# Will this change to a Trainium2 kernel pass its check?

The kernel runs 3 model parts in a row (electra, cnx2, lstm) on the 8 cores of one Trainium2 chip. It is written with Tile and Bass and kept as a source tree under src/, which a build step joins into one file. The check builds it, runs it in the instruction-level simulator with the race detector on, and compares the outputs with a reference. The source before the change passes.

## The change

~~~diff
--- a/src/cnx2/layer.py
+++ b/src/cnx2/layer.py
@@ -1,11 +1,13 @@
 from src.cnx2 import conv, ffn, finish, prepare, response
 from src.common.exchange import Mail
 from src.common.pe import spin
-def run(env, s, loads):
+def run(env, s, loads, work):
     h_mail, y_mail = ([Mail(env, f"c_{n}{h}", renew=h == 1) for h in range(2)] for n in "hy")
     z_mail = Mail(env, "c_z", renew=True)
-    def load(mail):
-        env.stream.issue(s, loads.pop(0), gate=(mail.sent, mail.sent.n))
+    def pause(i, mail):
+        env.stream.issue(s, loads[i], gate=(mail.sent, mail.sent.n))
+        if i in work:
+            work[i](((1, 0), (1, 1), (0, 1)))
     s.meet(env.nc.scalar, env.nc.vector)
     for b in range(2):
         conv.norm(env, s, conv.conv(env, s, b, lambda k: k % 4 if b == 0 else k))
@@ -16,13 +18,13 @@
         prepare.fold_up(env, s, b)
         if b == 0:
             prepare.diagonals(env, s, 1, 0, 3)
-        load(h_mail[1])
+        pause(3 * b, h_mail[1])
         spin(env, s, (1, 0), 3)
         s.need(env.nc.tensor, f"c_wup{b}")
         spin(env, s, (1, 0), 2)
         ffn.up(env, s, b)
         response.share(env, s, b, z_mail)
-        load(z_mail)
+        pause(3 * b + 1, z_mail)
         spin(env, s, (3, 0), 2)
         s.need(env.nc.tensor, "c_gs")
         spin(env, s, (3, 0), 2)
@@ -30,7 +32,7 @@
             prepare.diagonals(env, s, 1, 3, 5)
         response.scale(env, s)
         ffn.down(env, s, b, y_mail)
-        load(y_mail[1])
+        pause(3 * b + 2, y_mail[1])
         if b == 0:
             prepare.diagonals(env, s, 1, 5, 7)
         spin(env, s, (3, 1), 3)
--- a/src/lstm/layer.py
+++ b/src/lstm/layer.py
@@ -4,7 +4,7 @@
 from src.common.pe import spin
 from src.electra import leave
 from src.lstm import prepare, rows
-from src.lstm.config import SLOTS, STEPS, TILES
+from src.lstm.config import STEPS, TILES
 from src.lstm.post import Post
 from src.lstm.recur import Recurrence
 Act = mybir.ActivationFunctionType
@@ -18,7 +18,7 @@
 RESIDUAL = {1: 0, 2: 1, 7: 2, 9: 3}
 STORES = {6: "e_y0all", 7: "l_y1r"}
 QUARTERS = {2: 1, 3: 1, 4: 1, 5: 1}
-SPINS = {0: 2, 1: 2, 3: 1, 4: 1, 5: 4, 7: 1}
+SPINS = {0: 4, 1: 3, 2: 1, 3: 3, 4: 2, 5: 3, 7: 3, 9: 2}
 def run(env, s, loads):
     mails = {n: Mail(env, f"l_{n}") for n in ("x0", "x1", "p0", "p1", "p2", "p3", "o0", "o1", "o2", "o3")}
     posts = [Post(env, s, g, steps, mails[f"x{g % 2}"], mails[f"p{g}"], mails[f"o{g}"], g == 3) for g, steps in enumerate(TILES)]
@@ -48,14 +48,14 @@
 def step(env, s, rec, posts, i, y0):
     nc = env.nc
     if i == 0:
-        env.stream.hold(nc.tensor, "l_bin", "l_win", "l_wback")
-        s.need(nc.tensor, "l_start")
+        env.stream.hold(nc.tensor, "l_bin", "l_wback")
+        s.need(nc.tensor, "l_start", "l_win")
         rec.bias(0)
         rec.gates_h(0, stop=False)
         s.need(nc.tensor, "y1t_first0")
-        rec.gates_x(0, (0, 1, 2, 6, 7, 8))
+        rec.gates_x(0, range(0, 3))
         s.need(nc.tensor, "y1t_first1")
-        rec.ready = s.pe(rec.gates_x(0, (3, 4, 5, 9, 10, 11), stop=True))
+        rec.ready = s.pe(rec.gates_x(0, range(3, 6), stop=True))
         s.need(nc.tensor, "y1t")
     else:
         rec.gates_h(i)
@@ -65,25 +65,23 @@
     rec.cell(i)
     if i + 1 < STEPS:
         rec.bias(i + 1)
-        rec.gates_x(i + 1, range(0, 5))
+        rec.gates_x(i + 1)
     else:
         stage(posts, "1.turn")
         spin(env, s, (0, 0), 1)
     rec.share(i)
     for _ in range(QUARTERS.get(i, 0)):
         y0.quarter(s)
-    if i + 1 < STEPS:
-        rec.gates_x(i + 1, range(5, SLOTS))
-    if i == 0:
+    if i == 1:
         prepare.mlp_columns(env, s)
-    if i == 1:
+    if i == 2:
         prepare.mlp_bias(env, s)
     for name in PLAN.get(i, []):
         stage(posts, name)
-    if i in (1, 2):
-        prepare.mlp_gain(env, s, range(6) if i == 1 else range(6, 12))
     if i in (2, 3):
-        prepare.mlp_sums(env, s, range(6) if i == 2 else range(6, 12), (3, 0))
+        prepare.mlp_gain(env, s, range(6) if i == 2 else range(6, 12))
+    if i in (3, 4):
+        prepare.mlp_sums(env, s, range(6) if i == 3 else range(6, 12), (3, 0))
     if i in SPINS:
         spin(env, s, (1, 0), SPINS[i])
     if i < 3:
--- a/src/lstm/prepare.py
+++ b/src/lstm/prepare.py
@@ -2,7 +2,8 @@
 from concourse.alu_op_type import AluOpType as Op
 from src.common import columns, fold
 from src.common.arena import BF16
-from src.lstm.config import BATCH, MID, SLOTS, V, weight_slot
+from src.cnx2.config import PAD
+from src.lstm.config import BATCH, MID, SLOTS, UNITS, V, XK, weight_slot
 Act = mybir.ActivationFunctionType
 def initial_rows(env, s):
     nc, a = env.nc, env.arena
@@ -26,6 +27,23 @@
     s.note("l_start", (s.dve, last))
     s.done(s.pe, m, "l_h0p")
     s.done(s.dve, last, "l_c0")
+def join(env, s, g, banks):
+    nc, a, w = env.nc, env.arena, env.arena["l_win"]
+    env.stream.hold(nc.tensor, "l_win", first=2 * g + 2)
+    for c, bank in enumerate(banks):
+        ps = s.take(bank)[:, PAD:PAD + 2 * UNITS].rearrange("p (k u) -> p k u", k=2)
+        for h in range(2):
+            mm = nc.tensor.matmul(ps, lhsT=a["ident"][:], rhs=w[:, XK * h + 2 * c:XK * h + 2 * c + 2, g, :], start=h == 0, stop=h == 1)
+        m, out = s.pe(mm), w[:, 2 * c:2 * c + 2, g, :]
+        if c == 1:
+            s.pe.hold(nc.scalar, m)
+            s.give(bank, s.act, s.act(nc.scalar.activation(out, ps, Act.Copy)))
+        else:
+            s.pe.hold(nc.vector, m)
+            s.give(bank, s.dve, s.dve(nc.vector.tensor_copy(out=out, in_=ps)))
+    s.note("l_win", (s.dve, s.dve.n), (s.act, s.act.n))
+    s.done(s.dve, s.dve.n, "l_win")
+    s.done(s.act, s.act.n, "l_win")
 def mlp_columns(env, s):
     nc, a = env.nc, env.arena
     env.stream.hold(nc.vector, "l_stage")
--- a/src/lstm/recur.py
+++ b/src/lstm/recur.py
@@ -22,9 +22,9 @@
         a = self.env.arena
         self.s.take((0, i % 2))
         return self.gates(i, lambda c: a["ones"][0:1, 0:BATCH], lambda c: a["l_bin"][:], [0], start=True)
-    def gates_x(self, i, slots, stop=False):
+    def gates_x(self, i, slots=range(XK), stop=False):
         a = self.env.arena
-        return self.gates(i, lambda c: a["y1t"][:, c % XK, BATCH * i:BATCH * i + BATCH], lambda c: a["l_win"][:, c, :, :], slots, stop=stop)
+        return self.gates(i, lambda c: a["y1t"][:, c, BATCH * i:BATCH * i + BATCH], lambda c: a["l_win"][:, c, :, :], slots, stop=stop)
     def gates_h(self, i, stop=True):
         a, nc = self.env.arena, self.env.nc
         if i in self.arrived:
--- a/src/schedule.py
+++ b/src/schedule.py
@@ -8,6 +8,7 @@
 from src.electra import loads as eloads
 from src.lstm import layer as lstm
 from src.lstm import loads as lloads
+from src.lstm import prepare as lprepare
 from src.lstm import rows as lrows
 def start(env, s):
     nc, groups = env.nc, env.stream.issue_groups
@@ -30,11 +31,11 @@
         wo, up, md = mlp[0:8], mlp[8:16], mlp[16:22]
         electra.run(env, s, cloads.small(env, 0) + w_in[0:1],
                     lambda: w0[0:1] + thin("sp", 0, 18) + lloads.initial(env),
-                    lambda i: ((lloads.state(env), cloads.small(env, 1)), (thin("pool", 18, 28),))[i])
-        pauses = [w0[1:] + thin("sp", 28, 32), w1[0:1] + w_in[1:3] + up[0:2], w1[1:] + w_in[3:5], w_in[5:7] + up[2:3],
-                  w_in[7:8] + up[3:8] + lloads.mlp_small(env), []]
-        cnx2.run(env, s, pauses)
-        posts = lstm.run(env, s, [wo[0:4], wo[4:8], md[0:2], md[2:4], md[4:6]])
+                    lambda i: ((lloads.state(env), cloads.small(env, 1)), ())[i])
+        pauses = [w0[1:] + thin("sp", 18, 21), w1[0:1] + w_in[1:3] + thin("sp", 21, 23), w1[1:] + w_in[3:5] + thin("sp", 23, 25),
+                  w_in[5:7] + thin("sp", 25, 28), w_in[7:8] + thin("sp", 28, 32) + wo + lloads.mlp_small(env), []]
+        cnx2.run(env, s, pauses, {p: lambda banks, g=g: lprepare.join(env, s, g, banks) for g, p in enumerate((2, 3, 4, 5))})
+        posts = lstm.run(env, s, [up[0:3], up[3:6], up[6:8], md[0:2], md[2:4], md[4:6]])
         banks = [b[:] for b in env.arena.banks]
         for line in (s.pe, s.act, s.dve):
             s.done(line, line.n, *banks)
~~~

## Review

The change folds both halves of the LSTM input weights in a new function join, drops half of the gates_x slots, and moves loads between pauses. What does src/schedule.py issue, and in which order, before the change?

~~~text
$ cat -n src/schedule.py | sed -n '1,60p'
1	from src.cnx2 import layer as cnx2
2	from src.cnx2 import loads as cloads
3	from src.common import columns, constants, exchange
4	from src.common.lines import section
5	from src.common.map import place
6	from src.electra import layer as electra
7	from src.electra import leave
8	from src.electra import loads as eloads
9	from src.lstm import layer as lstm
10	from src.lstm import loads as lloads
11	from src.lstm import rows as lrows
12	def start(env, s):
13	    nc, groups = env.nc, env.stream.issue_groups
14	    x, small = eloads.first(env)
15	    env.stream.issue(s, x)
16	    env.read_core_index("sp")
17	    groups(s, nc.scalar, small[0:2], small[2:3], small[3:])
18	    constants.build(env, s, 3072)
19	    exchange.hello(env, s)
20	    env.read_core_index("pool")
21	    groups(s, nc.gpsimd, eloads.residual(env), eloads.rows(env), columns.loads(env, "e_stage", eloads.vectors(env)))
22	def run(env):
23	    place(env.arena)
24	    constants.identity(env)
25	    with section(env, "main") as s:
26	        start(env, s)
27	        thin = lambda queue, a, b: lloads.w_back(env, queue)[a:b]
28	        w0, w1 = (cloads.weights(env, b) for b in range(2))
29	        w_in, mlp = lloads.w_in(env), lloads.mlp(env)
30	        wo, up, md = mlp[0:8], mlp[8:16], mlp[16:22]
31	        electra.run(env, s, cloads.small(env, 0) + w_in[0:1],
32	                    lambda: w0[0:1] + thin("sp", 0, 18) + lloads.initial(env),
33	                    lambda i: ((lloads.state(env), cloads.small(env, 1)), (thin("pool", 18, 28),))[i])
34	        pauses = [w0[1:] + thin("sp", 28, 32), w1[0:1] + w_in[1:3] + up[0:2], w1[1:] + w_in[3:5], w_in[5:7] + up[2:3],
35	                  w_in[7:8] + up[3:8] + lloads.mlp_small(env), []]
36	        cnx2.run(env, s, pauses)
37	        posts = lstm.run(env, s, [wo[0:4], wo[4:8], md[0:2], md[2:4], md[4:6]])
38	        banks = [b[:] for b in env.arena.banks]
39	        for line in (s.pe, s.act, s.dve):
40	            s.done(line, line.n, *banks)
41	    leave.store(env)
42	    lrows.store(env)
43	    for p in posts:
44	        p.store()
~~~

The lines gave the order: electra.run, then cnx2.run with six pauses, then lstm.run with five lists; w_in goes out in pieces 0:1, 1:3, 3:5, 5:7, 7:8. What memory does each piece of w_in, mlp and w_back use in src/lstm/loads.py?

~~~text
$ cat -n src/lstm/loads.py | sed -n '1,70p'
1	from concourse import bass
2	from src.common.stream import Load
3	from src.lstm.config import BATCH, CT, SLOTS, UNITS, V
4	def state(env):
5	    a, ins, u0 = env.arena, env.ins, env.pid["pool"] * UNITS
6	    return [Load("l_h0", a["l_h0"][:], ins["lstm_h0"]),
7	            *[Load("l_c0", a["l_c0"][BATCH * j:BATCH * j + BATCH, :], ins["lstm_c0"][:, bass.ds(u0 + V * j, V)]) for j in range(CT)]]
8	def initial(env):
9	    a, ins = env.arena, env.ins
10	    b_in = ins["lstm_b_in"].rearrange("(g u) -> g u", g=4)[:, bass.ds(env.pid["sp"] * UNITS, UNITS)]
11	    return [Load("l_bin", a["l_bin"][:], b_in.unsqueeze(0)), *[Load(f"l_{k}", a[f"l_{k}"][:], ins[f"lstm_{n}"].unsqueeze(0)) for k, n in (("bo", "b_o"), ("bmd", "b_mdown"))]]
12	def w_in(env):
13	    src = env.ins["lstm_w_in"].rearrange("(k p) (g u) -> p k g u", p=128, g=4)[:, :, :, bass.ds(env.pid["sp"] * UNITS, UNITS)]
14	    return [Load("l_win", env.arena["l_win"][:, 6 * h:6 * h + 6, g, :], src[:, 6 * h:6 * h + 6, g, :]) for g in range(4) for h in range(2)]
15	def w_back(env, queue="sp"):
16	    src = env.ins["lstm_w_back"].rearrange("(r s q) (g u) -> r g q s u", r=8, s=SLOTS, q=16, g=4)[:, :, :, :, bass.ds(env.pid[queue] * UNITS, UNITS)]
17	    return [Load("l_wback", env.arena["l_wback"][r:128:8, :, g, :], src[r, g]) for g in range(4) for r in range(8)]
18	def mlp_small(env):
19	    a, ins = env.arena, env.ins
20	    out = [Load("l_stage", a["l_stage"][SLOTS * i:SLOTS * i + SLOTS, :].rearrange("n (r q) -> n r q", r=8), ins[f"lstm_{n}"].rearrange("(r n q) -> n r q", r=8, n=SLOTS))
21	           for i, n in enumerate(("g_m", "b_m"))]
22	    out.append(Load("l_stage", a["l_stage"][2 * SLOTS:2 * SLOTS + 3, :], ins["lstm_b_mup"].rearrange("(n c) -> n c", c=128)))
23	    return out
24	def mlp(env):
25	    a, ins = env.arena, env.ins
26	    wo = ins["lstm_w_o"].rearrange("(r s q) c -> r q s c", r=8, s=SLOTS, q=16)
27	    out = [Load("l_wo", a["l_wo"][r:128:8, :, :], wo[r]) for r in range(8)]
28	    up = ins["lstm_w_mup"].rearrange("(r s q) c -> r q s c", r=8, s=SLOTS, q=16)
29	    out += [Load("l_wmup", a["l_wmup"][r:128:8, :, :], up[r]) for r in range(8)]
30	    down = ins["lstm_w_mdown"].rearrange("(m p) c -> p m c", p=128)
31	    return out + [Load("l_wmdown", a["l_wmdown"][:, :, 256 * n:256 * n + 256], down[:, :, 256 * n:256 * n + 256]) for n in range(6)]
~~~

In src/lstm/loads.py, w_in writes l_win by g (outer) and half h of six slots, w_back writes l_wback by rows r, and mlp gives eight l_wo, eight l_wmup, six l_wmdown loads. How do issue, gate, hold and first count in src/common/stream.py?

~~~text
$ cat -n src/common/stream.py | sed -n '1,40p'
1	RING = 16
2	LOADED = 16
3	class Load:
4	    def __init__(self, name, dst, src):
5	        self.name, self.dst, self.src = name, dst, src
6	class Stream:
7	    def __init__(self, env):
8	        self.env, self.at, self.own, self.here = env, 0, 0, {}
9	        self.ring = [env.tc.alloc_semaphore(f"load{i}") for i in range(RING)]
10	    def issue(self, s, loads, gate=None):
11	        eng = self.env.nc.sync
12	        if gate and loads:
13	            gate[0].hold(eng, gate[1])
14	        for load in loads:
15	            slot, turn = self.at % RING, self.at // RING
16	            self.at += 1
17	            if turn:
18	                eng.wait_ge(self.ring[slot], LOADED * turn)
19	            self.start(s, eng, load, self.ring[slot], LOADED * (turn + 1))
20	    def issue_groups(self, s, eng, *groups):
21	        for group in groups:
22	            self.own += 1
23	            sem = self.env.tc.alloc_semaphore(f"own{self.own}")
24	            for load in group:
25	                self.start(s, eng, load, sem, LOADED * len(group))
26	    def start(self, s, eng, load, sem, count):
27	        eng.dma_start(out=load.dst, in_=load.src).then_inc(sem, LOADED)
28	        self.here.setdefault(load.name, []).append((sem, count))
29	        s.done_at.setdefault((sem, count), []).append(self.env.arena[load.name][:])
30	    def ends(self):
31	        last = {}
32	        for marks in self.here.values():
33	            for sem, count in marks:
34	                last[sem.num] = (sem, max(count, last.get(sem.num, (sem, 0))[1]))
35	        return list(last.values())
36	    def hold(self, engine, *names, first=None):
37	        for name in names:
38	            last = {sem.num: (sem, count) for sem, count in self.here[name][:first]}
39	            for sem, count in last.values():
40	                engine.wait_ge(sem, count)
~~~

The schedule and load lines did not show how a line, take, give, need, note and done behave. How are they defined in src/common/lines.py?

~~~text
$ cat -n src/common/lines.py | sed -n '1,59p'
1	from contextlib import contextmanager
2	class Line:
3	    def __init__(self, tc, name, step=1, fresh=False):
4	        self.sem, self.step, self.n, self.name = tc.alloc_semaphore(name, fresh=fresh), step, 0, name
5	    def __call__(self, inst):
6	        inst.then_inc(self.sem, self.step)
7	        self.n += self.step
8	        return self.n
9	    def hold(self, engine, mark):
10	        engine.wait_ge(self.sem, mark)
11	class Section:
12	    def __init__(self, env, done):
13	        self.env, self.done_at, self.board, self.credit, self.settled = env, done, {}, {}, set()
14	        self.pe, self.act, self.dve, self.pool = env.lines
15	    def done(self, line, mark, *names):
16	        whole = [self.env.arena[n][:] if isinstance(n, str) else self.env.arena.pair_of(n) for n in names]
17	        self.done_at.setdefault((line.sem, mark), []).extend(whole)
18	    def settle(self, engine, *keep):
19	        last, kept = {}, {line.sem.num for line in (*self.env.lines, *keep)}
20	        for line in self.env.transfers:
21	            if line.n and line.sem.num not in kept:
22	                last[line.sem.num] = (line.sem, line.n)
23	                self.settled.add(line.sem.num)
24	        for sem, mark in self.env.stream.ends():
25	            last[sem.num] = (sem, mark)
26	        for sem, mark in last.values():
27	            engine.wait_ge(sem, mark)
28	        dropped = [self.done_at.pop(key) for key in list(self.done_at) if key[0].num in last]
29	        listed = {t.tensor.name for tensors in self.done_at.values() for t in tensors}
30	        bare = {t.tensor.name: t for tensors in dropped for t in tensors if t.tensor.name not in listed}
31	        self.done_at.setdefault((self.pe.sem, self.pe.n), []).extend(bare.values())
32	    def close_lines(self):
33	        for line in (*self.env.lines, *self.env.transfers):
34	            if line.n and line.sem.num not in self.settled:
35	                self.done_at.setdefault((line.sem, line.n), [])
36	    def note(self, name, *marks):
37	        self.board[name] = marks
38	    def need(self, engine, *names):
39	        for name in names:
40	            for line, mark in self.board[name]:
41	                line.hold(engine, mark)
42	    def meet(self, *engines):
43	        for engine in engines:
44	            for line in self.env.lines:
45	                line.hold(engine, line.n)
46	    def give(self, bank, line, mark):
47	        self.credit[bank] = (line, mark)
48	    def take(self, bank):
49	        if bank in self.credit:
50	            line, mark = self.credit.pop(bank)
51	            line.hold(self.env.nc.tensor, mark)
52	        return self.env.arena.banks[bank[0]][:, bank[1], :]
53	@contextmanager
54	def section(env, name):
55	    done = {}
56	    with env.tc.tile_critical(name=name, done=done):
57	        sec = Section(env, done)
58	        yield sec
59	        sec.close_lines()
~~~

The schedule and load lines did not show where l_win, l_wmup and l_wo lie. What offsets does src/common/map.py give?

~~~text
$ cat -n src/common/map.py | sed -n '1,19p'
1	from src.cnx2 import plan as cnx2
2	from src.common import constants
3	from src.common.arena import TOTAL, nbytes
4	from src.electra import plan as electra
5	from src.lstm import plan as lstm
6	def place(a):
7	    small = a.stack(0, constants.PLAN + cnx2.CONSTS + cnx2.SHARED + lstm.CONSTS)
8	    weights = a.stack(small, electra.WEIGHTS)
9	    assert a.stack(small, lstm.MLP + lstm.POST_ROWS) <= weights
10	    kept = a.stack(weights, electra.KEPT + cnx2.MAIL + cnx2.KEPT)
11	    state = a.stack(kept, lstm.STATE)
12	    a.stack(kept + nbytes(*lstm.STATE[0][1:]), lstm.LAST)
13	    a.stack(kept + sum(nbytes(*t[1:]) for t in lstm.STATE[0:3]) + 1024, electra.ROWS)
14	    bridge = a.stack(state, electra.CONSTS + electra.BRIDGE)
15	    work = max(a.stack(bridge, electra.FRONT), a.stack(bridge, electra.BACK), a.stack(state, cnx2.WORK))
16	    cweights = a.stack(work, cnx2.WEIGHTS)
17	    assert a.stack(work, lstm.POST) <= cweights
18	    end = a.stack(cweights, lstm.RECUR + lstm.STORED)
19	    assert end <= TOTAL
~~~

The earlier lines did not show the order of the CNX2 layer around the pauses. What runs before and after each load call in src/cnx2/layer.py?

~~~text
$ cat -n src/cnx2/layer.py | sed -n '1,44p'
1	from src.cnx2 import conv, ffn, finish, prepare, response
2	from src.common.exchange import Mail
3	from src.common.pe import spin
4	def run(env, s, loads):
5	    h_mail, y_mail = ([Mail(env, f"c_{n}{h}", renew=h == 1) for h in range(2)] for n in "hy")
6	    z_mail = Mail(env, "c_z", renew=True)
7	    def load(mail):
8	        env.stream.issue(s, loads.pop(0), gate=(mail.sent, mail.sent.n))
9	    s.meet(env.nc.scalar, env.nc.vector)
10	    for b in range(2):
11	        conv.norm(env, s, conv.conv(env, s, b, lambda k: k % 4 if b == 0 else k))
12	        conv.share(env, s, h_mail)
13	        if b == 0:
14	            finish.enter(env, s)
15	        finish.residual(env, s, b)
16	        prepare.fold_up(env, s, b)
17	        if b == 0:
18	            prepare.diagonals(env, s, 1, 0, 3)
19	        load(h_mail[1])
20	        spin(env, s, (1, 0), 3)
21	        s.need(env.nc.tensor, f"c_wup{b}")
22	        spin(env, s, (1, 0), 2)
23	        ffn.up(env, s, b)
24	        response.share(env, s, b, z_mail)
25	        load(z_mail)
26	        spin(env, s, (3, 0), 2)
27	        s.need(env.nc.tensor, "c_gs")
28	        spin(env, s, (3, 0), 2)
29	        if b == 0:
30	            prepare.diagonals(env, s, 1, 3, 5)
31	        response.scale(env, s)
32	        ffn.down(env, s, b, y_mail)
33	        load(y_mail[1])
34	        if b == 0:
35	            prepare.diagonals(env, s, 1, 5, 7)
36	        spin(env, s, (3, 1), 3)
37	        finish.add(env, s, b == 1)
38	    for h in range(2):
39	        s.need(env.nc.gpsimd, f"c_y1{h}")
40	        m = h_mail[h].send(env, env.arena["y1all"][:, h, :, :], env.arena["c_y1"][:, h, :], "repeat", "R p f -> S p R f")
41	        s.note(f"y1all{h}", (h_mail[h].arrived, m))
42	        h_mail[h].close(s, [f"c_hall{h}", "y1all"], [f"c_h{h}", "c_y1"])
43	        y_mail[h].close(s, ["c_recv"], ["c_send"])
44	    z_mail.close(s, ["c_sizes"], ["c_ssq"])
~~~

The earlier lines did not show the order inside the LSTM layer. What does src/lstm/layer.py load, hold and run at each step?

~~~text
$ cat -n src/lstm/layer.py | sed -n '1,80p'
1	from concourse import mybir
2	from src.common import tables
3	from src.common.exchange import Mail
4	from src.common.pe import spin
5	from src.electra import leave
6	from src.lstm import prepare, rows
7	from src.lstm.config import SLOTS, STEPS, TILES
8	from src.lstm.post import Post
9	from src.lstm.recur import Recurrence
10	Act = mybir.ActivationFunctionType
11	PLAN = {
12	    4: ["0.project"], 5: ["0.flip", "0.share_x"], 6: ["0.scale", "0.up"], 7: ["0.turn", "0.down0"], 8: ["0.down12", "0.share_parts", "1.project"],
13	    9: ["1.flip", "1.share_x", "0.total"], 10: ["0.share_out", "1.scale", "1.up"], 11: ["2.project", "1.down0"],
14	}
15	TAIL = ["3.project", "2.flip", "2.share_x", "3.flip", "3.share_x", "sqrt", "1.down12", "x 1.share_parts", "2.scale", "2.up", "3.scale", "3.up_a",
16	        "2.turn", "3.up_b", "2.down", "2.share_parts", "3.turn", "3.down", "3.share_parts", "1.total", "1.share_out", "2.total", "2.share_out",
17	        "3.total", "3.share_out"]
18	RESIDUAL = {1: 0, 2: 1, 7: 2, 9: 3}
19	STORES = {6: "e_y0all", 7: "l_y1r"}
20	QUARTERS = {2: 1, 3: 1, 4: 1, 5: 1}
21	SPINS = {0: 2, 1: 2, 3: 1, 4: 1, 5: 4, 7: 1}
22	def run(env, s, loads):
23	    mails = {n: Mail(env, f"l_{n}") for n in ("x0", "x1", "p0", "p1", "p2", "p3", "o0", "o1", "o2", "o3")}
24	    posts = [Post(env, s, g, steps, mails[f"x{g % 2}"], mails[f"p{g}"], mails[f"o{g}"], g == 3) for g, steps in enumerate(TILES)]
25	    rec, y0 = Recurrence(env, s), leave.Share(env)
26	    tables.warm(env, s, Act.Sigmoid)
27	    rows.gather(env, s)
28	    for i in range(STEPS):
29	        step(env, s, rec, posts, i, y0)
30	        env.stream.issue(s, loads[i] if i < len(loads) else [], gate=(s.dve, rec.copied))
31	        if i in STORES:
32	            s.done(s.dve, rec.copied, STORES[i])
33	    rec.close()
34	    for name in TAIL:
35	        if name == "sqrt":
36	            tables.warm(env, s, Act.Sqrt)
37	            continue
38	        if name == "3.project":
39	            rec.mails[(STEPS - 1) % 2].arrived.hold(env.nc.tensor, rec.arrived[STEPS])
40	        if name.startswith("x "):
41	            s.need(env.nc.gpsimd, "x3")
42	        stage(posts, name.removeprefix("x "))
43	    s.settle(env.nc.scalar, *(p.o_mail.arrived for p in posts), y0.mail.arrived)
44	    return posts
45	def stage(posts, name):
46	    g, what = name.split(".")
47	    getattr(posts[int(g)], what)()
48	def step(env, s, rec, posts, i, y0):
49	    nc = env.nc
50	    if i == 0:
51	        env.stream.hold(nc.tensor, "l_bin", "l_win", "l_wback")
52	        s.need(nc.tensor, "l_start")
53	        rec.bias(0)
54	        rec.gates_h(0, stop=False)
55	        s.need(nc.tensor, "y1t_first0")
56	        rec.gates_x(0, (0, 1, 2, 6, 7, 8))
57	        s.need(nc.tensor, "y1t_first1")
58	        rec.ready = s.pe(rec.gates_x(0, (3, 4, 5, 9, 10, 11), stop=True))
59	        s.need(nc.tensor, "y1t")
60	    else:
61	        rec.gates_h(i)
62	        for e in (nc.vector, nc.gpsimd):
63	            rec.mails[(i - 1) % 2].arrived.hold(e, rec.arrived[i])
64	        next(p for p in posts if i - 1 in p.steps).keep(i - 1)
65	    rec.cell(i)
66	    if i + 1 < STEPS:
67	        rec.bias(i + 1)
68	        rec.gates_x(i + 1, range(0, 5))
69	    else:
70	        stage(posts, "1.turn")
71	        spin(env, s, (0, 0), 1)
72	    rec.share(i)
73	    for _ in range(QUARTERS.get(i, 0)):
74	        y0.quarter(s)
75	    if i + 1 < STEPS:
76	        rec.gates_x(i + 1, range(5, SLOTS))
77	    if i == 0:
78	        prepare.mlp_columns(env, s)
79	    if i == 1:
80	        prepare.mlp_bias(env, s)
~~~

The lines gave these: issue follows step(i) in src/lstm/layer.py line 30, hold covers only loads already recorded in here, and up is loaded by row r over all slots. Hazards: l_wmup at step 2 before up[6:8] is issued, PSUM banks at joins, PAD zeros, notes for l_win. Which waits do the prepare functions make?

~~~text
$ cat -n src/lstm/prepare.py | sed -n '1,67p'
1	from concourse import mybir
2	from concourse.alu_op_type import AluOpType as Op
3	from src.common import columns, fold
4	from src.common.arena import BF16
5	from src.lstm.config import BATCH, MID, SLOTS, V, weight_slot
6	Act = mybir.ActivationFunctionType
7	def initial_rows(env, s):
8	    nc, a = env.nc, env.arena
9	    env.stream.hold(nc.gpsimd, "l_h0")
10	    h0 = a["l_h0p"][:].rearrange("b (s c) -> b s c", s=SLOTS)
11	    m = s.pool(nc.gpsimd.tensor_copy(out=h0.rearrange("b s (q r) -> b s q r", r=8), in_=a["l_h0"][:].rearrange("b (r s q) -> b s q r", r=8, q=16)))
12	    s.note("l_h0p", (s.pool, m))
13	    s.done(s.pool, m, "l_h0", "l_h0p")
14	def initial(env, s, bank):
15	    nc, a = env.nc, env.arena
16	    h0, ps = a["l_h0p"][:].rearrange("b (s c) -> b s c", s=SLOTS), s.take(bank).bitcast(BF16)
17	    s.need(nc.tensor, "l_h0p")
18	    for c in range(SLOTS):
19	        mm = nc.tensor.transpose(ps[:, BATCH * c:BATCH * c + BATCH], h0[:, weight_slot(c), :], a["ident"][0:BATCH, 0:BATCH])
20	    m = s.pe(mm)
21	    s.pe.hold(nc.vector, m)
22	    m2 = s.dve(nc.vector.tensor_copy(out=a["l_hT"][:, 0, :], in_=ps[:, 0:SLOTS * BATCH]))
23	    s.give(bank, s.dve, m2)
24	    env.stream.hold(nc.vector, "l_c0")
25	    last = s.dve(nc.vector.tensor_copy(out=a["l_gc"][:, V:2 * V], in_=a["l_c0"][:]))
26	    s.note("l_start", (s.dve, last))
27	    s.done(s.pe, m, "l_h0p")
28	    s.done(s.dve, last, "l_c0")
29	def mlp_columns(env, s):
30	    nc, a = env.nc, env.arena
31	    env.stream.hold(nc.vector, "l_stage")
32	    out, src = a["l_staged"], a["l_stage"]
33	    s.dve(nc.vector.tensor_copy(out=out[:], in_=src[:]))
34	    s.dve.hold(nc.vector, s.dve.n)
35	    m = s.dve(nc.vector.tensor_copy(out=out[0:2 * SLOTS, :].rearrange("n (q r) -> n q r", r=8), in_=src[0:2 * SLOTS, :].rearrange("n (r q) -> n q r", r=8)))
36	    s.dve.hold(nc.tensor, m)
37	    s.done(s.dve, m, "l_stage")
38	    columns.turn(env, s, "l_staged", 27, (3, 1), "l_col", "l_colb")
39	def mlp_bias(env, s):
40	    nc, a, col, colb = env.nc, env.arena, env.arena["l_col"], env.arena["l_colb"]
41	    env.stream.hold(nc.tensor, "l_wmup")
42	    s.need(nc.tensor, "l_colb")
43	    m = fold.bias(env, s, a["l_wmup"], SLOTS, 3, colb[:, 12:24], col[:, 24:27], a["l_bmup"][:], (3, 1))
44	    s.note("l_bmup", (s.dve, m), (s.pe, s.pe.n))
45	    s.done(s.pe, s.pe.n, "l_colb")
46	def mlp_gain(env, s, ks):
47	    a = env.arena
48	    s.need(env.nc.scalar, "l_bmup", "l_colb")
49	    for k in ks:
50	        w = a["l_wmup"][:, k, :]
51	        m = s.act(env.nc.scalar.activation(w, w, Act.Copy, scale=a["l_col"][:, k:k + 1]))
52	    for name in ("l_wmup", f"l_wmup_{ks[0]}"):
53	        s.note(name, (s.act, m))
54	    s.done(s.act, m, "l_wmup", "l_col")
55	def mlp_sums(env, s, ks, bank):
56	    nc, a = env.nc, env.arena
57	    ps = (s.take(bank) if ks[0] == 0 else a.banks[bank[0]][:, bank[1], :])[:, 0:MID]
58	    s.need(nc.tensor, f"l_wmup_{ks[0]}")
59	    for k in ks:
60	        mm = nc.tensor.matmul(ps, lhsT=a["ones"][:], rhs=a["l_wmup"][:, k, :], start=k == 0, stop=k == SLOTS - 1)
61	    if ks[-1] == SLOTS - 1:
62	        s.pe.hold(nc.vector, s.pe(mm))
63	        m = s.dve(nc.vector.tensor_scalar(out=a["l_sums"][:], in0=ps, scalar1=-1.0, scalar2=None, op0=Op.mult))
64	        s.give(bank, s.dve, m)
65	        s.note("l_sums", (s.dve, m))
66	        s.done(s.pe, s.pe.n, "ones", "l_wmup")
67	        s.done(s.dve, m, "l_sums")
~~~

In src/lstm/prepare.py line 41, mlp_bias holds the l_wmup loads recorded so far; the change puts it in step 2, while line 30 of src/lstm/layer.py issues up[6:8] only after step 2. That hazard looks real. The lines read so far did not show which engine and which columns fold.bias reads. What does src/common/fold.py do with l_wmup?

~~~text
$ cat -n src/common/fold.py | sed -n '1,15p'
1	from concourse.alu_op_type import AluOpType as Op
2	def bias(env, s, w, kt, mt, col, b_up, out, bank):
3	    nc, ps = env.nc, s.take(bank)
4	    for m in range(mt):
5	        for k in range(kt):
6	            mm = nc.tensor.matmul(ps[:, m:m + 1], lhsT=w[:, k, 128 * m:128 * m + 128], rhs=col[:, k:k + 1], start=k == 0, stop=k == kt - 1)
7	    m = s.pe(mm)
8	    s.pe.hold(nc.vector, m)
9	    m = s.dve(nc.vector.tensor_tensor(out=out, in0=ps[:, 0:mt], in1=b_up, op=Op.add))
10	    s.give(bank, s.dve, m)
11	    return m
12	def gain(env, s, w, col, ks):
13	    for k in ks:
14	        m = s.dve(env.nc.vector.tensor_scalar_mul(w[:, k, :], w[:, k, :], col[:, k:k + 1]))
15	    return m
~~~

fold.py lines 4 to 6 read all partitions of l_wmup on the PE. The joins at pauses 2 to 5 write columns from PAD within banks, and the earlier lines did not show who else takes PSUM banks (1, 0), (1, 1) and (0, 1). When are the banks written and given in src/cnx2/ffn.py?

~~~text
$ cat -n src/cnx2/ffn.py | sed -n '1,72p'
1	from concourse import mybir
2	from concourse.alu_op_type import AluOpType as Op
3	from src.cnx2.config import COL, HK, KT, MT, OWN, PAD, POS, WIN
4	from src.common.pe import zero
5	from src.common.views import windows
6	Act = mybir.ActivationFunctionType
7	UP = ((3, 0), (3, 1), (0, 0))
8	def up(env, s, b):
9	    nc, a, pe, act, dve = env.nc, env.arena, s.pe, s.act, s.dve
10	    s.need(nc.tensor, f"c_wup{b}", "ones", "zeros")
11	    for k in range(KT if b == 0 else 0):
12	        zero(env, s.take((k // 2, k % 2)))
13	    ps = [s.take(bank)[:, PAD:PAD + POS] for bank in UP]
14	    hall = [a[f"c_hall{h}"][:].rearrange("p r (k t) -> p r k t", k=HK) for h in range(2)]
15	    def part(m, h):
16	        for i in range(HK):
17	            k = HK * h + i
18	            mm = nc.tensor.matmul(ps[m].rearrange("p (r t) -> p r t", t=OWN), lhsT=a[f"c_wup{b}"][:, k, 128 * m:128 * m + 128],
19	                                  rhs=hall[h][:, :, i, :], start=k == 0, stop=k == KT - 1)
20	        return mm
21	    s.need(nc.tensor, "c_hall0")
22	    part(0, 0)
23	    part(1, 0)
24	    s.need(nc.tensor, "c_hall1")
25	    marks = [pe(part(0, 1)), pe(part(1, 1))]
26	    part(2, 0)
27	    marks.append(pe(part(2, 1)))
28	    for m in range(MT):
29	        pe.hold(nc.scalar, marks[m])
30	        g = act(nc.scalar.activation(a["c_hid"][:, m, :], ps[m], Act.Gelu_apprx_tanh, bias=a[f"c_bup{b}"][:, m:m + 1]))
31	        s.give(UP[m], act, g)
32	        act.hold(nc.vector, g)
33	        q = dve(nc.vector.scalar_tensor_tensor(out=a["c_junk"][:, m, :], in0=a["c_hid"][:, m, :], scalar=1.0, in1=a["c_hid"][:, m, :], op0=Op.mult, op1=Op.mult, accum_out=a["c_ssq"][:, m:m + 1]))
34	    s.note("c_ssq", (dve, q))
35	    s.note("c_hid", (act, g))
36	    s.done(pe, pe.n, "c_hall0", "c_hall1", f"c_wup{b}")
37	    s.done(act, g, f"c_bup{b}")
38	    s.done(dve, dve.n, "c_junk", "c_ssq")
39	def down(env, s, b, mail):
40	    nc, a, pe, act, dve = env.nc, env.arena, s.pe, s.act, s.dve
41	    ps = [s.take((k // 2, k % 2)) for k in range(KT)]
42	    w, evac, ls = a[f"c_wdown{b}"], [], a[f"c_col{b}"][:, COL["ls"]:COL["ls"] + KT]
43	    env.stream.hold(nc.tensor, f"c_wdown{b}")
44	    s.need(nc.tensor, "c_hid_0")
45	    for k in range(KT):
46	        nc.tensor.matmul(ps[k][:, PAD:PAD + POS], lhsT=w[:, 0, 128 * k:128 * k + 128], rhs=a["c_hid"][:, 0, :], start=True, stop=False)
47	    s.need(nc.tensor, "c_hid_1", "c_hid_2")
48	    for e in (nc.scalar, nc.vector):
49	        mail[0].sent.hold(e, mail[0].sent.n)
50	        mail[1].sent.hold(e, mail[1].sent.n)
51	    for k in range(KT):
52	        for m in (1, 2):
53	            mm = nc.tensor.matmul(ps[k][:, PAD:PAD + POS], lhsT=w[:, m, 128 * k:128 * k + 128], rhs=a["c_hid"][:, m, :], start=False, stop=m == 2)
54	        mark = pe(mm)
55	        src = windows(ps[k], 0, OWN, 8, WIN)
56	        dst = a["c_send"][:, k // HK, :, :].rearrange("p s (k t) -> p s k t", k=HK)[:, :, k % HK, :]
57	        if k % 2 == 0:
58	            pe.hold(nc.scalar, mark)
59	            evac.append((act, act(nc.scalar.activation(dst, src, Act.Copy, scale=ls[:, k:k + 1]))))
60	        else:
61	            pe.hold(nc.vector, mark)
62	            evac.append((dve, dve(nc.vector.tensor_scalar_mul(dst, src, ls[:, k:k + 1]))))
63	        s.give((k // 2, k % 2), *evac[k])
64	        if k % HK == HK - 1:
65	            h = k // HK
66	            for line, m in evac[-2:]:
67	                line.hold(nc.gpsimd, m)
68	            arrived = mail[h].send(env, a["c_recv"][:, h, :, :], a["c_send"][:, h, :, :].rearrange("p s f -> p (s f)"), "rearrange", "R p (S f) -> S p R f")
69	            s.note(f"c_recv{h}", (mail[h].arrived, arrived))
70	    s.done(pe, pe.n, f"c_wdown{b}", "c_hid")
71	    s.done(act, act.n, "c_send", f"c_col{b}")
72	    s.done(dve, dve.n, "c_send", f"c_col{b}")
~~~

ffn.py line 12 zeroes banks that a join may touch, and its line 63 gives credits for (1, 0), (1, 1) and (0, 1). In layer.py line 20 spin on bank (1, 0) follows the pause-3 join, whose c = 0 result is copied from that bank by the vector engine. Does spin take the bank or write it unguarded?

~~~text
$ cat -n src/common/pe.py | sed -n '1,10p'
1	def zero(env, bank):
2	    a = env.arena
3	    return env.nc.tensor.matmul(bank, lhsT=a["ones"][:], rhs=a["zeros"][:], start=True, stop=True)
4	def spin(env, s, bank, n):
5	    a, ps = env.arena, s.take(bank)
6	    for _ in range(n):
7	        for j in range(4):
8	            env.nc.tensor.matmul(ps[32 * j:32 * j + 32, :], lhsT=a["ones"][:, 0:32], rhs=a["zeros"][:], start=True, stop=True)
9	def transpose(env, out, src, ident):
10	    return env.nc.tensor.matmul(out, lhsT=src, rhs=ident, start=True, stop=True)
~~~

In src/common/pe.py line 5 spin takes its bank, so it waits for the join's copy. The earlier lines did not show what the simulator does when an engine reads bytes last written through another tensor. Where does the library speak of reads of overwritten tensors?

~~~text
$ grep -rnE 'AddressConflict|belongs to|last written (by|through)|holds? (the )?(data|bytes) of|[Rr]ead(s|ing)? (of )?(unwritten|garbage|uninit)' lib/concourse
(library or docs, not printed)
~~~

The search pointed to bass_interp_rust.pyi line 461, a setting, on by default, under which a read raises if it meets unwritten bytes or bytes that another tensor wrote last. The decisive hazard is l_wmup in step 2. Open are the overlap of l_wmup with particular electra tiles, and the exact times of the step-2 reads and DMAs. What does the check report?

## Verdict

1. The change moves all eight l_wmup loads (up) from the CNX2 pauses into lstm.run as up[0:3], up[3:6], up[6:8], and moves mlp_bias from step 1 to step 2.
2. Before, up was issued by pause 4, so the hold in src/lstm/prepare.py line 41 covered all eight loads.
3. Now src/lstm/layer.py lines 29 and 30 trace step(i) first and issue loads[i] after it. When mlp_bias is traced in step 2, Stream.here records six l_wmup loads; hold (stream.py line 38) waits for those. up[6:8] comes afterwards, and nothing orders the PE behind it.
4. Load r fills partitions r:128:8 for all slots (loads.py line 29). fold.bias (fold.py line 6) reads all partitions, so rows with r = 6 and 7 are unwritten as l_wmup; map.py places the tile over the electra weights region.
5. Joins: holds 2g+2 at pauses 2 to 5 match issued w_in pieces 0:1, 1:3, 3:5, 5:7, 7:8. Banks (1, 0), (1, 1), (0, 1) are taken and given; spin takes its bank too (pe.py line 5). Columns from PAD onward spare the left padding. The new note orders step 0 behind the copies. No failure was found there.
6. Open: whether the detector meets the late DMA first as a data race. The PE likely reads before those DMAs land, and the simulator has a check on bytes not written through the tensor read, so bad read weighs most.

Forecast: bad read.

## The check

~~~text
tile_stack_electra_cnx2_lstm.py: 41 modules, 1752 lines
E   concourse.bass_interp.WorkerFailure: Worker process crashed during simulation: 1 (exit code 1), 2 (exit code 1), 3 (exit code 1), 4 (exit code 1), 5 (exit code 1), 6 (exit code 1), 7 (exit code 1), 8 (exit code 1)
E   Worker 1 raised RuntimeError: Attempt to read data for sbuf tensor timed_kernel/l_wmup_132 (id: 43) accessed memory that's potentially conflicting with
E     - timed_kernel/e_wqk_126 (debug: Some(OpDebugInfo(OpDebugInfoData { op_name: None, tensorizer_id: None, filename: Some("tile_stack_electra_cnx2_lstm.py"), lineno: Some(22), bass_funcname: Some("common_arena__Arena.stack"), kernel_name: Some("test_tile_stack_electra_cnx2_lstm:timed_kernel"), 
E    [len(self.mem_ids) = 141]
E   caused by RuntimeError: in instruction I-2341: OpDebugInfo(OpDebugInfoData { op_name: None, tensorizer_id: None, filename: Some("tile_stack_electra_cnx2_lstm.py"), lineno: Some(581), bass_funcname: Some("common_fold__bias"), kernel_name: Some("test_tile_stack_electra_cnx2_lstm:timed_kernel"), 
E   (The other workers' errors are in this exception's `raised`, and on stderr.)
1 failed
~~~

## Finding the cause

The check answered with a bad read: worker 1 read l_wmup in fold.bias and met bytes of e_wqk. Where in the changed src/ do the LSTM load lists and the calls of mlp_bias, mlp_gain and mlp_sums stand now?

~~~text
$ grep -rnE 'up\[|md\[|mlp_(bias|gain|sums|columns)|loads\[i\]' src
src/electra/loads.py:22:            *[Load("e_wup", a["e_wup"][:, :, 512 * g:512 * g + 512], up[:, :, 512 * g:512 * g + 512]) for g in range(4)]]
src/cnx2/layer.py:8:        env.stream.issue(s, loads[i], gate=(mail.sent, mail.sent.n))
src/schedule.py:38:        posts = lstm.run(env, s, [up[0:3], up[3:6], up[6:8], md[0:2], md[2:4], md[4:6]])
src/lstm/layer.py:30:        env.stream.issue(s, loads[i] if i < len(loads) else [], gate=(s.dve, rec.copied))
src/lstm/layer.py:76:        prepare.mlp_columns(env, s)
src/lstm/layer.py:78:        prepare.mlp_bias(env, s)
src/lstm/layer.py:82:        prepare.mlp_gain(env, s, range(6) if i == 2 else range(6, 12))
src/lstm/layer.py:84:        prepare.mlp_sums(env, s, range(6) if i == 3 else range(6, 12), (3, 0))
src/lstm/prepare.py:47:def mlp_columns(env, s):
src/lstm/prepare.py:57:def mlp_bias(env, s):
src/lstm/prepare.py:64:def mlp_gain(env, s, ks):
src/lstm/prepare.py:73:def mlp_sums(env, s, ks, bank):
src/lstm/loads.py:29:    out += [Load("l_wmup", a["l_wmup"][r:128:8, :, :], up[r]) for r in range(8)]
~~~

The lines show that src/schedule.py line 38 hands lstm.run the lists up[0:3], up[3:6], up[6:8]; with the diff, they show that step 2 calls mlp_bias before line 30 of src/lstm/layer.py issues the third list. Does the kernel pass once all eight up loads are issued after steps 0 and 1?

The message names a read of l_wmup in common_fold__bias that found bytes of e_wqk, an electra weight tile at the same place. The change to line 38 of src/schedule.py splits the eight l_wmup loads over the lists after steps 0, 1 and 2. src/lstm/layer.py traces step(i) first and issues loads[i] at line 30 afterwards. mlp_bias runs inside step 2 and holds the l_wmup loads recorded in Stream.here, which are up[0:6] at that point. The loads up[6:8], which fill partitions r:128:8 for r = 6 and 7, are issued after it without any wait of the PE. The matmuls of fold.bias read all 128 partitions, so those rows still held the electra weights.

~~~diff
--- a/src/schedule.py
+++ b/src/schedule.py
@@ -35,7 +35,7 @@
         pauses = [w0[1:] + thin("sp", 18, 21), w1[0:1] + w_in[1:3] + thin("sp", 21, 23), w1[1:] + w_in[3:5] + thin("sp", 23, 25),
                   w_in[5:7] + thin("sp", 25, 28), w_in[7:8] + thin("sp", 28, 32) + wo + lloads.mlp_small(env), []]
         cnx2.run(env, s, pauses, {p: lambda banks, g=g: lprepare.join(env, s, g, banks) for g, p in enumerate((2, 3, 4, 5))})
-        posts = lstm.run(env, s, [up[0:3], up[3:6], up[6:8], md[0:2], md[2:4], md[4:6]])
+        posts = lstm.run(env, s, [up[0:4], up[4:8], md[0:2], md[2:4], md[4:6]])
         banks = [b[:] for b in env.arena.banks]
         for line in (s.pe, s.act, s.dve):
             s.done(line, line.n, *banks)
~~~

All eight l_wmup loads are recorded before step 2 is traced, so the hold in mlp_bias covers them and the bad read should go away. The l_wmdown loads return to the steps they had before the change. The kernel likely passes, with the folded l_win and the moved MLP preparation kept.

~~~text
tile_stack_electra_cnx2_lstm.py: 41 modules, 1752 lines
Relative error of output 0 in the simulator: 4.166e-03
Relative error of output 1 in the simulator: 5.172e-03
Relative error of output 2 in the simulator: 6.189e-03
1 passed
~~~

## Why

The changed src/schedule.py gave lstm.run the l_wmup loads as up[0:3], up[3:6] and up[6:8]. In src/lstm/layer.py, step(i) is traced before loads[i] is issued, so mlp_bias, moved to step 2, came before up[6:8]. Its hold covered the six l_wmup loads then in Stream.here. fold.bias reads all partitions, including those the last two loads fill. The run stopped there with a bad read of l_wmup, on bytes of e_wqk; the message names no partition. With up[0:4] and up[4:8] issued after steps 0 and 1, the check passed. That patch also moved each l_wmdown list one step earlier, which the runs do not separate.

In these runs, the hold in mlp_bias sufficed where all eight l_wmup loads were issued before it in traced order, and fell short where two were issued after it.

Read before the verdict: src/schedule.py:1-60, src/lstm/loads.py:1-70, src/common/stream.py:1-40, src/common/lines.py:1-59, src/common/map.py:1-19, src/cnx2/layer.py:1-44, src/lstm/layer.py:1-80, src/lstm/prepare.py:1-67, src/common/fold.py:1-15, src/cnx2/ffn.py:1-72, src/common/pe.py:1-10.
